# Will this change to a Trainium2 kernel pass its check?

The kernel runs 3 model parts in a row (nemotron, olmoe, olmo) on the 8 cores of one Trainium2 chip. It is written with Tile and Bass and kept as a source tree under src/, which a build step joins into one file. The check builds it, runs it in the instruction-level simulator with the race detector on, and compares the outputs with a reference. The source before the change passes.

## The change

~~~diff
--- a/src/olmo/values.py
+++ b/src/olmo/values.py
@@ -12,8 +12,9 @@
         weighted_values(L, g, start=g == 0)
         if g == 3:
             new_token_weights(L)
+        if g == 6:
             denominators(L)
-        if g == 7:
+        if g == 8:
             add_new_token(L)
     mix_to_rows(L)
 def softmax(L):
--- a/src/olmoe/loads.py
+++ b/src/olmoe/loads.py
@@ -29,9 +29,9 @@
     return loads
 def load_ahead(L):
     L.w = {}
-    L.stream.load("e_q", qkv_loads(L, ("w_q",)))
+    L.stream.load("e_qk", qkv_loads(L, ("w_q", "w_k")))
 def load_behind(L, ready):
-    L.stream.load("e_kv", qkv_loads(L, ("w_k", "w_v")), ready)
+    L.stream.load("e_v", qkv_loads(L, ("w_v",)), ready)
 def load_half_0(L):
     loads = out_loads(L)
     for name in ("w_gate", "w_up"):
~~~

## Review

The change moves the denominators and add_new_token steps in src/olmo/values.py and regroups the w_q, w_k and w_v loads in src/olmoe/loads.py. What do the functions in src/olmo/values.py read and write, and what is the loop range around the moved calls?

~~~text
$ cat -n src/olmo/values.py | sed -n '1,72p'
1	from src.common.base import ALU, AXIS, BF16, F32
2	from src.common.exchange import SLOTS
3	from src.common.norms import times
4	from src.common.pe import accumulate, by_dve, in_banks, transposed
5	from src.common.softmax import exp_rows
6	from src.olmo.config import B, GP, HD, HL, NG, NJ, NJ1, PAIRS, SCALE
7	def mix(L):
8	    softmax(L)
9	    transpose_weights(L)
10	    L.ps_mix = L.ps("mix", [128, PAIRS])
11	    for g in range(NG):
12	        weighted_values(L, g, start=g == 0)
13	        if g == 3:
14	            new_token_weights(L)
15	            denominators(L)
16	        if g == 7:
17	            add_new_token(L)
18	    mix_to_rows(L)
19	def softmax(L):
20	    nc, tile = L.nc, L.sb.weights.tile
21	    mx = tile([128, 5], F32, "mx")
22	    for k, ps in enumerate(L.ps_s):
23	        nc.vector.tensor_reduce(mx[:, k : k + 1], ps[:], AXIS.X, ALU.max)
24	    m, nb = tile([128, 1], F32, "m"), tile([128, 1], F32, "nb")
25	    nc.vector.tensor_reduce(m[:], mx[:], AXIS.X, ALU.max)
26	    times(nc, nb[:], m[:], -SCALE)
27	    L.e = tile([128, NJ1 * 128], BF16, "e")
28	    L.sums = tile([128, 5], F32, "sums")
29	    for k, ps in enumerate(L.ps_s):
30	        e = L.e[:, 512 * k : 512 * k + (512 if k < 4 else 128)]
31	        exp_rows(nc, e, ps[:], nb[:], L.sums[:, k : k + 1], scale=SCALE)
32	def transpose_weights(L):
33	    L.et = L.sb.weights.tile([128, NJ1, PAIRS], BF16, "et")
34	    blocks = [L.e[:, 128 * j : 128 * (j + 1)] for j in range(NJ1)]
35	    transpose = transposed(L, blocks, L.perm[:].rearrange("p s t i -> p (s t i)"))
36	    in_banks(L, "et", L.et[:], (NJ1 + 1) // 2, transpose, BF16, by_dve(L))
37	def denominators(L):
38	    nc, tile = L.nc, L.sb.weights.tile
39	    den = tile([128, 1], F32, "den")
40	    nc.vector.tensor_reduce(den[:], L.sums[:], AXIS.X, ALU.add)
41	    nc.vector.reciprocal(den[:], den[:])
42	    diag = tile([128, PAIRS], F32, "diag_den")
43	    times(nc, diag[:], L.perm_f[:].rearrange("p s t i -> p (s t i)"), den[:])
44	    ps = L.ps("den", [128, PAIRS])
45	    nc.tensor.matmul(ps[:], L.c.ones_f[:], diag[:], start=True, stop=True)
46	    L.rden = tile([128, PAIRS], F32, "rden")
47	    nc.vector.tensor_copy(L.rden[:], ps[:])
48	def weighted_values(L, g, start):
49	    cols = slice(g * GP, (g + 1) * GP)
50	    pairs = ((v, L.et[:, j, cols]) for j, v in enumerate(L.w["v_past"][g]))
51	    accumulate(L.nc, L.ps_mix[:, cols], pairs, start=start, skip_group_check=True)
52	def new_token_weights(L):
53	    nc, tile = L.nc, L.sb.weights.tile
54	    ps = L.ps("new", [128, PAIRS])
55	    nc.tensor.matmul(ps[:], L.c.ones[:], L.et[:, NJ, :], start=True, stop=True)
56	    weight = tile([128, PAIRS], F32, "new_weight")
57	    nc.vector.tensor_copy(weight[:], ps[:])
58	    L.new = tile([128, PAIRS], F32, "new_value")
59	    by_pair = [t[:].rearrange("p (b h) -> p h b", h=HL) for t in (L.new, weight)]
60	    nc.vector.tensor_tensor(by_pair[0], L.ps_v[:], by_pair[1], ALU.mult)
61	def add_new_token(L):
62	    accumulate(L.nc, L.ps_mix[:], [(L.c.ident_f[:], L.new[:])], start=False, skip_group_check=True)
63	def mix_to_rows(L):
64	    nc, tile = L.nc, L.sb.weights.tile
65	    mt = tile([128, HL, B], BF16, "mixt")
66	    nc.vector.tensor_tensor(
67	        mt[:], L.ps_mix[:].rearrange("p (b h) -> p h b", h=HL), L.rden[:].rearrange("p (b h) -> p h b", h=HL), ALU.mult
68	    )
69	    L.a_mine = tile([B, HL * HD], BF16, "a_mine")
70	    rows = L.a_mine[:].rearrange("b (h e) -> b h e", h=HL)
71	    in_banks(L, "mixt", rows, HL, transposed(L, [mt[:, h, :] for h in range(HL)]), BF16, by_dve(L))
72	    L.xchg.gather(L.a_all[:], L.a_mine[:], SLOTS, untracked=True)
~~~

src/olmoe/loads.py is the second edited file. How are the loads e_q and e_kv built there, and what does load_behind wait on before it starts?

~~~text
$ cat -n src/olmoe/loads.py | sed -n '1,44p'
1	from src.common.base import BF16
2	from src.common.stream import BESIDE, Load, cut, rows_of
3	from src.olmoe.config import DC, HL, KT, XC, XT
4	def qkv_loads(L, names):
5	    loads = []
6	    for n in names:
7	        tile = L.sb.w_qkv.tile([128, KT, DC], BF16, n)
8	        rows = L.ins[n].rearrange("(g u k) n -> g u k n", g=2, k=KT)
9	        loads += [Load(tile, rows[g], tile[g::2], BESIDE) for g in range(2)]
10	        L.w[n] = [tile[:, k] for k in range(KT)]
11	    return loads
12	def out_loads(L):
13	    loads, L.w["w_o"] = cut(L.sb.w_o, "wo", L.ins["w_o"].rearrange("(h p) c -> p h c", h=HL), [1] * HL, BESIDE)
14	    return loads
15	def half_loads(L, c, name, area, experts=range(XC)):
16	    loads = []
17	    for e in experts:
18	        half = L.ins[name][e].rearrange("(c p j) f -> c p j f", c=2, j=8)[c]
19	        some, L.w[name, e, c] = cut(area, f"{name}{e}_{c}", half, [8], BESIDE)
20	        loads += some
21	    return loads
22	def down_loads(L):
23	    loads, L.w["w_down"] = [], []
24	    for x in range(XT):
25	        sizes = [4] if x < XT - 1 else [2, 2]
26	        some, rows = cut(L.sb.w_down, f"wd{x}", rows_of(L.ins["w_down"][x], 4), sizes, BESIDE)
27	        loads += some
28	        L.w["w_down"].append(rows)
29	    return loads
30	def load_ahead(L):
31	    L.w = {}
32	    L.stream.load("e_q", qkv_loads(L, ("w_q",)))
33	def load_behind(L, ready):
34	    L.stream.load("e_kv", qkv_loads(L, ("w_k", "w_v")), ready)
35	def load_half_0(L):
36	    loads = out_loads(L)
37	    for name in ("w_gate", "w_up"):
38	        loads += half_loads(L, 0, name, L.sb.half_0)
39	    L.stream.load("e_half_0", loads)
40	def load_gate_1(L):
41	    L.stream.load("e_gate_1", half_loads(L, 1, "w_gate", L.sb.gate_1, range(XC - 1)))
42	def load_up_1(L):
43	    last = half_loads(L, 1, "w_gate", L.sb.gate_1_last, [XC - 1])
44	    L.stream.load("e_up_1", last + half_loads(L, 1, "w_up", L.sb.up_1))
~~~

values.py calls weighted_values for g in range(NG), with rden read in mix_to_rows; loads.py splits q from k and v, with load_behind taking ready. What is NG in src/olmo/config.py, and does the loop reach g == 6 and g == 8?

~~~text
$ cat -n src/olmo/config.py | sed -n '1,41p'
1	from src.common.base import EVERY
2	B = 48
3	D = 2048
4	DC = D // 128
5	HL = 2
6	HD = 128
7	S = 256
8	NL = HL * HD
9	FL = 1024
10	FB = FL // 128
11	PAIRS = B * HL
12	GP = 8
13	NG = PAIRS // GP
14	SG = 128 // GP
15	NJ = S // SG
16	NJ1 = NJ + 1
17	EPS = 1e-06
18	SCALE = 0.088388348
19	NT = 4
20	NR = NG // NT
21	NEG = -(2.0**100)
22	ROW = NL // 2 + 2
23	ROWS2 = 64 + B
24	UP = slice(64, 64 + B)
25	def input_shard_spec():
26	    cols = (None, EVERY)
27	    return {
28	        "w_q": cols,
29	        "w_k": cols,
30	        "w_v": cols,
31	        "g_qn": (EVERY,),
32	        "g_kn": (EVERY,),
33	        "k_past": (None, EVERY, None, None),
34	        "v_past": (None, EVERY, None, None),
35	        "w_o": cols,
36	        "g_a2": (EVERY,),
37	        "w_gate": cols,
38	        "w_up": cols,
39	        "w_down": (EVERY, None),
40	        "g_m2": (EVERY,),
41	    }
~~~

NG is 96 // 8 = 12, so both g == 6 and g == 8 occur. loads.py hands its loads to L.stream.load under a name, with ready only in load_behind. How does src/common/stream.py issue a load, which queue does it use, and what does it do with ready and with names?

~~~text
$ cat -n src/common/stream.py | sed -n '1,50p'
1	from typing import Any, NamedTuple
2	from src.common.base import BF16, KIB
3	from src.common.order import hold
4	BESIDE = 2 * KIB
5	class Load(NamedTuple):
6	    tile: Any
7	    source: Any
8	    part: Any = None
9	    piece: int | None = None
10	    def start(self, queue):
11	        kw = {} if self.piece is None else {"max_dma_last_dim": self.piece}
12	        return queue.dma_start(out=self.tile[:] if self.part is None else self.part, in_=self.source, **kw)
13	def cut(area, name, source, sizes, piece=None):
14	    loads, slices, at = [], [], 0
15	    for n in sizes:
16	        tile = area.tile([source.shape[0], n, *source.shape[2:]], BF16, f"{name}_{at}")
17	        loads.append(Load(tile, source[:, at : at + n], piece=piece))
18	        slices += [tile[:, i] for i in range(n)]
19	        at += n
20	    return loads, slices
21	def rows_of(weight, k):
22	    return weight.rearrange("(p k) n -> p k n", k=k)
23	class Stream:
24	    LANES = 8
25	    def __init__(self, tc):
26	        self.tc, self.nc = tc, tc.nc
27	        self.lanes = [tc.alloc_semaphore(f"lane{k}") for k in range(self.LANES)]
28	        self.loads, self.last = 0, {}
29	    def load(self, name, loads, after=()):
30	        done, count = {}, {}
31	        with self.tc.tile_critical(name=f"load_{name}", done=done) as section:
32	            for load in loads:
33	                lane = self.lanes[self.loads % self.LANES]
34	                self.loads += 1
35	                if before := count.get(lane, 0):
36	                    self.nc.sync.wait_ge(lane, before)
37	                count[lane] = before + 16
38	                load.start(self.nc.sync).then_inc(lane, 16)
39	                done[lane, count[lane]] = [load.tile]
40	                self.last[lane] = load.tile
41	        for one in after:
42	            hold(self.tc, section, one, "DMA engines reserved for an exchange")
43	    def small(self, name, loads):
44	        sem = self.tc.alloc_semaphore(f"small_{name}")
45	        tiles = list({id(load.tile): load.tile for load in loads}.values())
46	        with self.tc.tile_critical(name=f"small_{name}", done={(sem, 16 * len(loads)): tiles}):
47	            for load in loads:
48	                load.start(self.nc.scalar).then_inc(sem, 16)
49	    def landed(self):
50	        return list(self.last.values())
~~~

Stream.load issues loads on nc.sync over eight lanes, writes a lane wait only within a section, and calls hold for each entry of after. load_ahead and load_behind in src/olmoe/loads.py fill L.sb.w_qkv tiles. Where in src/ are these functions called, and where are w_qkv and the names e_q and e_kv named?

~~~text
$ grep -rnE 'load_ahead|load_behind|w_qkv|e_q\b|e_kv|e_qk|"e_' src
src/nemotron/plan.py:5:    "w_qkv": Span(SIDE, 30 * KIB, "n.start", "n.attend"),
src/nemotron/loads.py:25:            some, slices = cut(L.sb.w_qkv, f"{name}{b}", by_partition(L.ins[name])[:, b], [n] * (XC // n))
src/schedule.py:57:    e_loads.load_ahead(e)
src/schedule.py:59:    e.x = e.sb.x.tile([NEXT_T, NEXT_D], BF16, "e_x")
src/schedule.py:64:        n_finish.hand_over(n, e.x, lambda ready: (e_loads.load_behind(e, [ready]), e_prepare.spread_input_gain(e)))
src/schedule.py:104:        o_qkv.rotate_qk(o)
src/olmoe/experts.py:17:    L.stream.load("e_down", down_loads(L))
src/olmoe/experts.py:29:    with relay(L, "e_gather", moved=(L.x2, L.take, L.gm)) as by_hand:
src/olmoe/experts.py:64:    hid = L.sb.early.tile([128, F], BF16, "e_hid", at=0)
src/olmoe/plan.py:4:    "w_qkv": Span(SIDE, 24 * KIB, "n.down", "e.attend"),
src/olmoe/prepare.py:22:    L.eps = const([128, 1], F32, "e_eps")
src/olmoe/loads.py:7:        tile = L.sb.w_qkv.tile([128, KT, DC], BF16, n)
src/olmoe/loads.py:30:def load_ahead(L):
src/olmoe/loads.py:32:    L.stream.load("e_q", qkv_loads(L, ("w_q",)))
src/olmoe/loads.py:33:def load_behind(L, ready):
src/olmoe/loads.py:34:    L.stream.load("e_kv", qkv_loads(L, ("w_k", "w_v")), ready)
src/olmoe/loads.py:39:    L.stream.load("e_half_0", loads)
src/olmoe/loads.py:41:    L.stream.load("e_gate_1", half_loads(L, 1, "w_gate", L.sb.gate_1, range(XC - 1)))
src/olmoe/loads.py:44:    L.stream.load("e_up_1", last + half_loads(L, 1, "w_up", L.sb.up_1))
src/olmoe/attend.py:40:    L.rstd = L.sb.const.tile([T, 1], F32, "e_rstd")
src/olmoe/attend.py:79:    L.v = L.sb.work.tile([T, HL, HD], BF16, "e_v")
src/olmo/plan.py:4:    "w_qkv": Span(MID, 24 * KIB, "e.down", "o.attend"),
src/olmo/loads.py:6:        some, L.w[name] = cut(L.sb.w_qkv, name, rows_of(L.ins[name], DC), [DC], BESIDE)
src/olmo/qkv.py:32:def rotate_qk(L):
~~~

The grep gave the calls in src/schedule.py, likely the place where the stages of the three layers are ordered. Which stages stand around the OLMoE loads, in what order?

~~~text
$ cat -n src/schedule.py | sed -n '1,80p'
1	from src.common.base import BF16
2	from src.common.layer import Layer
3	from src.common.pe import keep_warm
4	from src.nemotron import down as n_down
5	from src.nemotron import finish as n_finish
6	from src.nemotron import loads as n_loads
7	from src.nemotron.attend import attend as n_attend
8	from src.nemotron.config import NEXT_D, NEXT_T
9	from src.nemotron.plan import BANKS as N_BANKS
10	from src.nemotron.project import project as n_project
11	from src.nemotron.start import start as n_start
12	from src.nemotron.up import expand as n_expand
13	from src.olmo import finish as o_finish
14	from src.olmo import loads as o_loads
15	from src.olmo import prepare as o_prepare
16	from src.olmo import project as o_project
17	from src.olmo import qkv as o_qkv
18	from src.olmo.mlp import mlp
19	from src.olmo.plan import BANKS as O_BANKS
20	from src.olmo.scores import all_scores, first_keys, open_scores
21	from src.olmo.values import mix
22	from src.olmoe import attend as e_attend
23	from src.olmoe import finish as e_finish
24	from src.olmoe import loads as e_loads
25	from src.olmoe import prepare as e_prepare
26	from src.olmoe.down import down as e_down
27	from src.olmoe.experts import expand as e_expand
28	from src.olmoe.experts import gather as e_gather
29	from src.olmoe.overflow import TRANSFERS as OVERFLOW_TRANSFERS
30	from src.olmoe.overflow import hidden_overflow
31	from src.olmoe.overflow import make_room as make_overflow_room
32	from src.olmoe.plan import BANKS as E_BANKS
33	from src.olmoe.rows import rows, share
34	WARM_X = 14
35	def run(p):
36	    n = Layer(p, "nemotron", p.outs[0], N_BANKS, warm_cols=128)
37	    e = Layer(p, "olmoe", p.outs[1], E_BANKS)
38	    o = Layer(p, "olmo", p.outs[2], O_BANKS)
39	    nemotron(p.arena.enter, n, e)
40	    olmoe(p.arena.enter, n, e, o)
41	    olmo(p.arena.enter, n, e, o, p)
42	def nemotron(enter, n, e):
43	    enter("n.start")
44	    n_start(n)
45	    enter("n.attend")
46	    n_attend(n)
47	    enter("n.project")
48	    sent = n_project(n)
49	    enter("n.up")
50	    n.own.fetch()
51	    n_loads.load_third(n, [sent])
52	    n.c.fill_rest()
53	    e_prepare.load_small_inputs(e)
54	    e_prepare.make_constants(e)
55	    n_expand(n)
56	    enter("n.down")
57	    e_loads.load_ahead(e)
58	    e_prepare.finish_constants(e)
59	    e.x = e.sb.x.tile([NEXT_T, NEXT_D], BF16, "e_x")
60	    room = (*n_down.make_room(n), *n_finish.make_room(n), e.x)
61	    with n.xchg.block("sum", room, n_down.TRANSFERS + n_finish.TRANSFERS):
62	        n_down.contract(n)
63	        enter("n.finish")
64	        n_finish.hand_over(n, e.x, lambda ready: (e_loads.load_behind(e, [ready]), e_prepare.spread_input_gain(e)))
65	def olmoe(enter, n, e, o):
66	    enter("e.attend")
67	    room = (*e_attend.make_room(e), *n_down.make_late_room(n))
68	    with e.xchg.block("rows", room, e_attend.TRANSFERS + n_down.LATE_TRANSFERS):
69	        n_loads.load_last(n)
70	        e_loads.load_half_0(e)
71	        e_attend.attend(e)
72	        n_finish.store(n, e.x)
73	        enter("e.rows")
74	        rows(e, lambda: n_down.contract_last(n))
75	        enter("e.share")
76	        share(e, lambda: n_down.send_last(n))
77	    enter("e.gather")
78	    room = (*make_overflow_room(e), *e_finish.make_room(e), *o_qkv.make_early_room(o))
79	    with e.xchg.block("hidden", room, OVERFLOW_TRANSFERS + e_finish.TRANSFERS + 1):
80	        e_gather(e)
~~~

load_ahead runs at n.down and load_behind within n.finish. Hazards: (a) w_k landing on live SIDE bytes; (b) w_k losing its hold during an exchange; (c) lane semaphore counts. The grep gave src/olmoe/plan.py line 4 with w_qkv at SIDE for 24 KiB from n.down to e.attend, and src/nemotron/plan.py line 5 with w_qkv at SIDE for 30 KiB until n.attend. Which Nemotron spans hold SIDE bytes at n.down or later, where OLMoE's w_k may now land earlier?

~~~text
$ cat -n src/nemotron/plan.py | sed -n '1,37p'
1	from src.common.arena import LOW, MID, R1, R2, R3, R5, R6, SIDE, Span
2	from src.common.base import KIB
3	AREAS = {
4	    "w_up": Span(LOW, 54 * KIB, "n.start", "n.up"),
5	    "w_qkv": Span(SIDE, 30 * KIB, "n.start", "n.attend"),
6	    "w_o": Span(R3, 18 * KIB, "n.start", "n.project"),
7	    "w_down": Span(MID, 36 * KIB, "n.up", "n.down"),
8	    "w_down_late": Span(MID + 52 * KIB, 12 * KIB, "e.attend", "e.rows"),
9	    "w_down_last": Span(R2, 6 * KIB, "e.attend", "e.rows"),
10	    "x": Span(R2, 12 * KIB, "n.start", "n.attend"),
11	    "u": Span(LOW + 54 * KIB, 9984, "n.start", "n.attend"),
12	    "work": Span(MID, 54 * KIB, "n.start", "n.project"),
13	    "mix_all": Span(MID + 54 * KIB, 9216, "n.attend", "n.project"),
14	    "x2_all": Span(LOW + 54 * KIB, 9216, "n.project", "n.up"),
15	    "norm2": Span(SIDE, 16 * KIB, "n.project", "n.up"),
16	    "tail": Span(SIDE + 24 * KIB, 8 * KIB, "n.up", "e.rows"),
17	    "part": Span(MID + 54 * KIB, 6144, "n.down", "n.finish"),
18	    "recv": Span(R3, 6144, "n.down", "n.finish"),
19	    "own_rest": Span(R5 + 4608, 512, "n.finish", "e.attend"),
20	    "rest": Span(R2 + 8 * KIB, 4 * KIB, "n.down", "e.attend"),
21	    "x_rows": Span(MID + 16 * KIB, 4 * KIB, "e.attend", "e.attend"),
22	    "recv_late": Span(R6 + 2048, 3072, "e.attend", "e.gather"),
23	    "last": Span(R6 + 5120, 544, "n.up", "e.gather"),
24	    "part_late": Span(SIDE + 20 * KIB, 3072, "e.rows", "e.rows"),
25	    "own_last": Span(R5 + 5120, 512, "e.gather", "o.finish"),
26	    "rest_last": Span(LOW + 60 * KIB, 4 * KIB, "o.project", "o.finish"),
27	    "keep": Span(R1, 4096, "n.start", "n.finish"),
28	}
29	BANKS = {
30	    "warm": 7, "warm_mix": 2, "warm_x2": 6,
31	    "c_row": 6, "xT": (0, 1, 2, 3, 4, 5, 6), "gb1": 4, "tabs": 3, "rstd": 3, "rep": (0, 4),
32	    "kk": 7, "z": (5, 6, 4), "zv": 2, "kr": 2, "vp": 3, "gt": (1, 7, 3, 3),
33	    "s": (1, 0, 7), "pT": (1, 0, 7), "o": (5, 6, 3), "cb": 4,
34	    "gb2": 3, "x2": (3, 4, 6), "sums": 5, "tot": 7,
35	    "up": (0, 1, 2, 5, 6), "down": (3, 4, 7, 0, 2, 5, 6, 1), "down_late": (5, 6, 7, 1),
36	    "resid": (3, 4), "red": (0, 6, 1, 2), "red_late": 7,
37	}
~~~

plan.py gives norm2 SIDE for 16 KiB until n.up. Open: SIDE+8 KiB, which was norm2 until n.up, the lanes, and the exchange. Which stream loads precede or separate load_ahead and load_behind in src/nemotron/loads.py?

~~~text
$ cat -n src/nemotron/loads.py | sed -n '1,62p'
1	from src.common.activations import norm_table
2	from src.common.base import BF16, F32, N_CORES
3	from src.common.stream import BESIDE, Load, cut
4	from src.nemotron.config import D, HEADS, KT, ROT, T, TH, TQ, XB, XC
5	def by_partition(w):
6	    return w.rearrange("(b p c) f -> p b c f", b=XB, p=128)
7	def load_inputs(L):
8	    nc, ins, work = L.nc, L.ins, L.sb.work
9	    L.x = [L.sb.x.tile([TH + 1, 2, D // XB], BF16, f"x{b}") for b in range(XB)]
10	    x = ins["x"].rearrange("(a p) (b f) -> b p a f", p=TH, b=XB)
11	    L.x_loads = [nc.sync.dma_start(out=L.x[b][0:TH], in_=x[b]) for b in range(XB)]
12	    L.gb1_rows = work.tile([2 * XB, D // XB], BF16, "gb1_rows")
13	    rows = lambda i: L.gb1_rows[i * XB : (i + 1) * XB]
14	    loads = [Load(L.gb1_rows, ins[v][:].rearrange("(b f) -> b f", b=XB), rows(i)) for i, v in enumerate(("g_a", "b_a"))]
15	    L.stream.small("n_gains1", loads)
16	    L.trig = work.tile([2 * TQ, T // TQ, ROT], BF16, "trig")
17	    part = lambda i: L.trig[i * TQ : (i + 1) * TQ]
18	    loads = [Load(L.trig, ins[v].rearrange("(q s) f -> q s f", q=TQ), part(i)) for i, v in enumerate(("cos", "sin"))]
19	    L.stream.small("n_trig", loads)
20	    norm_table(nc)
21	def k_q_v(L):
22	    loads = []
23	    for name, n in (("w_k", XC), ("w_q", 4), ("w_v", XC)):
24	        for b in range(XB):
25	            some, slices = cut(L.sb.w_qkv, f"{name}{b}", by_partition(L.ins[name])[:, b], [n] * (XC // n))
26	            loads += some
27	            L.w.setdefault(name, []).extend(slices)
28	    return loads
29	def out_proj(L):
30	    wo = L.ins["w_o"].rearrange("(r h p) f -> h p r f", r=N_CORES, h=HEADS)
31	    loads, L.w["w_o"] = zip(*(cut(L.sb.w_o, f"wo{h}", wo[h], [N_CORES]) for h in range(HEADS)))
32	    return sum(loads, [])
33	def norm2_gains(L):
34	    names = ("g_m", "b_m")
35	    L.gb2_rows = [L.sb.work.tile([KT, 128], BF16, f"{name}_rows") for name in names]
36	    return [Load(t, L.ins[name][:].rearrange("(k p) -> k p", p=128)) for t, name in zip(L.gb2_rows, names)]
37	def up_proj(L, n, lo, hi):
38	    wu = L.ins["w_up"].rearrange("(r n p) f -> n p r f", r=N_CORES, n=3)
39	    loads, slices = cut(L.sb.w_up, f"wu{n}_{lo}", wu[n][:, lo:hi], [hi - lo])
40	    L.w["w_up"] |= {(n, r): one for r, one in zip(range(lo, hi), slices)}
41	    return loads
42	def down_proj(L, g, areas):
43	    wd = L.ins["w_down"].rearrange("(i p) f -> p i f", p=128)[:, :, g * 1024 : (g + 1) * 1024]
44	    every, L.w["w_down", g] = [], []
45	    for k, area in enumerate(areas):
46	        loads, slices = cut(area, f"wd{g}{k}", wd[:, 3 * k : 3 * k + 3], [3], BESIDE)
47	        every += loads
48	        L.w["w_down", g] += slices
49	    L.wd_tiles[g] = [one.tile for one in every]
50	    return every
51	def load_first(L):
52	    L.w, L.wd_tiles = {"w_up": {}}, {}
53	    L.stream.load("n_first", k_q_v(L) + out_proj(L) + up_proj(L, 0, 0, 2))
54	    L.stream.load("n_gains", norm2_gains(L))
55	def load_second(L):
56	    L.stream.load("n_second", up_proj(L, 0, 2, 4) + up_proj(L, 0, 4, 5), L.xchg.sent(L.mix_all[1]))
57	def load_third(L, behind):
58	    cuts = [(0, 5, 6), (0, 6, 8)] + [(n, r, r + 2) for n in (1, 2) for r in range(0, N_CORES, 2)]
59	    loads = [up_proj(L, *one) for one in cuts] + [down_proj(L, g, [L.sb.w_down] * 3) for g in range(2)]
60	    L.stream.load("n_third", sum(loads, []), behind)
61	def load_last(L):
62	    L.stream.load("n_last", down_proj(L, 2, (L.sb.w_down_late, L.sb.w_down_late, L.sb.w_down_last)))
~~~

nemotron/loads.py and schedule.py show no stream load between load_ahead and load_behind, so the lane sequence stays; hold at ready concerns w_v alone now. schedule.py runs n_down.contract between load_ahead and hand_over. Which transfers in src/nemotron/down.py could w_k's earlier place on nc.sync delay?

~~~text
$ cat -n src/nemotron/down.py | sed -n '1,43p'
1	from src.common.base import BF16, N_CORES
2	from src.common.exchange import SLICES
3	from src.common.order import relay
4	from src.common.pe import copy_by
5	from src.nemotron.config import FF_T, T
6	TRANSFERS = 2
7	LATE_TRANSFERS = 1
8	def make_room(L):
9	    L.recv = [L.sb.recv.tile([128, N_CORES, T], BF16, f"recv{g}") for g in range(2)]
10	    return L.recv
11	def make_late_room(L):
12	    L.recv.append(L.sb.recv_late.tile([128, N_CORES, T], BF16, "recv2"))
13	    return L.recv[2:]
14	def contract(L):
15	    for g in range(2):
16	        L.xchg.scatter(L.recv[g][:], down(L, g, L.sb.part, "down")[:], SLICES)
17	def contract_last(L):
18	    L.part_last = down(L, 2, L.sb.part_late, "down_late")
19	def send_last(L):
20	    L.xchg.scatter(L.recv[2][:], L.part_last[:], SLICES)
21	def down(L, g, area, banks):
22	    nc, w = L.nc, L.w["w_down", g]
23	    part, banks = area.tile([128, N_CORES, T], BF16, f"part{g}"), [L.ps(banks) for _ in range(4)]
24	    def out(c):
25	        return banks[c % 4][:, c // 4 * 256 : c // 4 * 256 + T]
26	    def mm(c, i):
27	        return nc.tensor.matmul(
28	            out(c), lhsT=w[i][:, c * 128 : (c + 1) * 128], rhs=L.hid[i][:],
29	            start=i == 0 and c < 4, stop=i == FF_T - 1, skip_group_check=True,
30	        )
31	    with relay(L, f"n_down{g}", read=(*L.wd_tiles[g], *L.hid), moved=(part, *banks)) as by_hand:
32	        for i in range(6):
33	            for c in range(N_CORES):
34	                mm(c, i)
35	        for c in range(N_CORES):
36	            if c >= 4:
37	                by_hand.pe_waits(c % 2, (c - 4) // 2 + 1)
38	            for i in range(6, FF_T):
39	                last = mm(c, i)
40	            by_hand.made(last)
41	        for c in range(N_CORES):
42	            by_hand.move(c % 2, c + 1, lambda: copy_by(nc, c)(out=part[:, c, :], in_=out(c)))
43	    return part
~~~

load_third makes 2+8=10 up and 2*3=6 down loads on 8 lanes: w_q's lanes last served up loads 8 and 9, w_k's served down loads 10 and 11. stream.py relies on tile_critical with done, whose treatment of a reused lane semaphore decides the lane hazard. How do docs describe done and reuse?

~~~text
$ grep -rnE 'done=|done\[|`done`' docs
(library or docs, not printed)
~~~

The grep pointed to docs/trainium-docs/programming-models/02-tile.md, lines 118 to 160, for done and sections that share a semaphore. Does a section wait for earlier sections on a shared semaphore, and what does the page say about earlier work on its tiles?

~~~text
$ cat -n docs/trainium-docs/programming-models/02-tile.md | sed -n '116,172p'
(library or docs, not printed)
~~~

02-tile.md lines 147, 151 to 157 showed for sections with done= that the count of a listed semaphore runs on between sections, the body's own wait_ge gains the entry count, an increment waits for the previous section's count, and that Tile holds each body instruction behind what came before on the tensors which that instruction touches; this closes the lanes. Left: the order between different tiles on SIDE bytes, and accesses outside that tracking. Where in src/ are dependencies dropped or sends untracked, and does any name norm2 or w_qkv tiles?

~~~text
$ grep -rnE 'untracked|let_go|declare_no_dep|received\(|\.reader\(|nc\.sync\.|norm2\.tile' src
src/nemotron/start.py:4:from src.common.order import let_go
src/nemotron/start.py:24:    let_go(L.tc, one, L.x_loads[b], "they write different partitions")
src/nemotron/norm2.py:11:    L.h2 = L.sb.norm2.tile([128, NO, N_CORES, 208], BF16, "h2")
src/nemotron/norm2.py:20:        L.xchg.received(one, L.x2_all[n])
src/nemotron/norm2.py:25:        out, each = L.tot[0:TH, 2 * a : 2 * a + 2], L.xchg.reader(L.part)
src/nemotron/norm2.py:36:    L.rows2 = L.sb.norm2.tile([128, FF_T, T], BF16, "rows2")
src/nemotron/project.py:24:        each = L.xchg.reader(L.mix_all[h])
src/nemotron/up.py:27:    relus = [L.sb.norm2.tile([128, T], F32, f"relu{k}") for k in range(3)]
src/nemotron/finish.py:12:    accumulate(nc, red, pairs, each=L.xchg.reader(recv), skip_group_check=True)
src/nemotron/loads.py:11:    L.x_loads = [nc.sync.dma_start(out=L.x[b][0:TH], in_=x[b]) for b in range(XB)]
src/common/stream.py:36:                    self.nc.sync.wait_ge(lane, before)
src/common/order.py:6:def let_go(tc, inst, one, reason):
src/common/order.py:7:    tc.declare_no_dep(inst.ins, one.ins, reason=reason)
src/common/routes.py:29:                tc.nc.sync.dma_start(out=out, in_=source)
src/common/exchange.py:4:from src.common.order import let_go
src/common/exchange.py:30:    def _broadcast(self, dst, src, untracked=False, **pattern):
src/common/exchange.py:31:        sem, own = self.slot(), self.slot() if untracked else None
src/common/exchange.py:34:        if untracked:
src/common/exchange.py:42:    def gather(self, dst, src, pattern=SLOTS, untracked=False):
src/common/exchange.py:43:        return self._broadcast(dst, src, untracked, repeat=pattern)
src/common/exchange.py:48:    def received(self, inst, tile):
src/common/exchange.py:50:            let_go(self.tc, inst, send, "the receive semaphore covers the send to oneself")
src/common/exchange.py:53:        return lambda inst: self.received(inst, tile)
src/olmo/values.py:72:    L.xchg.gather(L.a_all[:], L.a_mine[:], SLOTS, untracked=True)
src/olmo/project.py:41:    L.xchg.gather(L.b_all[:], L.b_mine[:], untracked=True)
~~~

norm2 tiles are placed in norm2.py and up.py without a dropped dependency on them. Verdict: does the check agree that neither edit opens a hazard?

## Verdict

1. The change issues w_k with w_q at n.down, outside the hold on ready; w_v keeps it. In mix, denominators moves to g == 6 and add_new_token to g == 8; NG is 96 // 8 = 12, so both run.
2. SIDE bytes: tile order and offsets stay. norm2 (SIDE, 16 KiB) ends at n.up; no dropped dependency names its h2, rows2 or relu tiles. 02-tile.md 153 covers earlier work on the tensors that the body accesses; the lines read do not settle the order between different pool tiles on the same bytes.
3. Lanes: n_third has 2+8+2*3 = 16 loads on 8 lanes, so w_k's lanes last served w_down loads that n_down.contract reads later. With done=, the count of a listed semaphore runs on from section to section, the entry count is added to the body's own wait_ge, and an increment waits for the previous section's count (02-tile.md 147, 157). e_qk has four loads, one on each of four lanes.
4. The lost hold kept w_k's load behind ready, with DMA engines reserved for an exchange as its stated reason; w_k's bytes are in none of the sum block's outputs, so likely only timing changes. Collective entry code was not read; it stays slightly open.
5. ps_mix: start stays at g == 0; the add now runs after groups 0 to 8 and before groups 9 to 11 write theirs.
6. rden is written before mix_to_rows reads it; weights tiles keep their order. The weightiest risk, step 3, is closed.

Forecast: passes.

## The check

~~~text
tile_stack_nemotron_olmoe_olmo.py: 49 modules, 2717 lines
Relative error of output 0 in the simulator: 6.282e-03
Relative error of output 1 in the simulator: 7.242e-03
Relative error of output 2 in the simulator: 8.831e-03
1 passed
~~~

## What the pass rests on

The check passed with output 2 at 8.831e-03, so the moved add at g == 8 still reached all columns. That rests on the sole start at g == 0 in values.py line 12. How do the docs and page 02-psum.md describe what a second start in the same bank does to columns already written?

~~~text
$ grep -rnE 'has_written|zero region|skip_group_check' docs/trainium-docs/memories/02-psum.md
(library or docs, not printed)
~~~

The docs page 06-advanced-details.md line 154 says that on TRN2 a start clears the written bits of the destination's whole 2 KiB bank in the 32-partition quadrants written. What does lib/concourse say of skip_group_check, which values.py lines 51 and 62 set?

~~~text
$ grep -rnE skip_group_check lib/concourse
(library or docs, not printed)
~~~

The page 02-psum.md, lines 105 to 169 and 226, showed that on TRN2 a start clears the written bits of the whole bank in the 32-partition quadrants it writes, that a later matmul without start replaces data where the bit is clear, and that skip_group_check takes a matmul out of the simulator's group check. lib/concourse showed declarations and one kernel that uses the flag. Does a start in each group spoil the add moved to g == 8?

The add moved to g == 8 covers all 96 columns of ps_mix and needs the written bits of groups 0 to 8 set and those of groups 9 to 11 clear. The single start at g == 0 guards this. With a start in every group, group 8 clears the bits of columns 0 to 63, so the add replaces their weighted past values; groups 9 to 11 clear the bits again and replace the new-token term in columns 72 to 95. The OLMo output should be wrong.

~~~diff
--- a/src/olmo/values.py
+++ b/src/olmo/values.py
@@ -9,7 +9,7 @@
     transpose_weights(L)
     L.ps_mix = L.ps("mix", [128, PAIRS])
     for g in range(NG):
-        weighted_values(L, g, start=g == 0)
+        weighted_values(L, g, start=True)
         if g == 3:
             new_token_weights(L)
         if g == 6:
~~~

Wrong values: the build and the run should finish without a race or deadlock, outputs 0 and 1 should stay near 6.3e-03 and 7.2e-03, and output 2 should exceed its error limit.

~~~text
tile_stack_nemotron_olmoe_olmo.py: 49 modules, 2717 lines
Relative error of output 0 in the simulator: 6.282e-03
Relative error of output 1 in the simulator: 7.242e-03
Relative error of output 2 in the simulator: 4.759e-01
E   AssertionError: relative error 4.759421e-01 > 2e-2 in output 2
E   assert 0.4759421073049551 < 0.02
1 failed
~~~

## Why

In src/olmo/values.py, weighted_values passes start=True for ps_mix in group 0 alone; the other groups and add_new_token pass False. 02-psum.md states for TRN2 that a start=True matmul clears the written bits of its whole 2 KiB bank in the 32-partition quadrants it writes; a matmul without start adds to data whose bit is set and replaces data whose bit is clear. So the add at g == 8 adds to columns 0 to 71 and comes first in 72 to 95, where groups 9 to 11 then add. With start=True in every group, output 2 rose from 8.831e-03 to 4.759e-01; the run does not separate the columns. No run isolates e_qk's missing hold, the lanes or the order behind norm2. In these runs, the add inside the loop held with a start in group 0 alone and failed with one in every group.

Read before the verdict: src/olmo/values.py:1-72, src/olmoe/loads.py:1-44, src/olmo/config.py:1-41, src/common/stream.py:1-50, src/schedule.py:1-80, src/nemotron/plan.py:1-37, src/nemotron/loads.py:1-62, src/nemotron/down.py:1-43, docs/trainium-docs/programming-models/02-tile.md:116-172.
